# Will this change to a Trainium2 kernel pass its check?

The kernel runs 3 model parts in a row (pythia1b, helium, granmoe) on the 8 cores of one Trainium2 chip. It is written with Tile and Bass and kept as a source tree under src/, which a build step joins into one file. The check builds it, runs it in the instruction-level simulator with the race detector on, and compares the outputs with a reference. The source before the change passes.

## The change

~~~diff
--- a/src/schedule.py
+++ b/src/schedule.py
@@ -64,6 +64,7 @@
     section.finish("x_own", k.small["rest"].now())
     section.finish("rows_2", k.small["biases"].now())
     section.finish("send_h", k.now("act"))
+    section.finish("piece_b send_early send_x stats turn row_max row_sum norm_scale moments", k.gate_up_done)
 def forget_first(k):
     k.hid_ready, k.joined = {key: None for key in k.hid_ready}, [None] * 7
     k.mixed = k.folded_early = k.keys_repeated = k.cleared = k.kept = None
@@ -112,6 +113,7 @@
     exchange.gather(k, "x", k.a["send_x"], k.a["recv_x"], k.shared, arrival(k, "read"))
 def end_of_layer_two(k):
     k.stream.feed(g_load.values(k) + g_load.output(k), arrival(k, "x"), sent(k, "rows_early"))
+    k.pe.wait_ge(k.counts["pe"].sem, 9999)
     take(h_body.down_lane(k, 0))
     h_body.send_lane(k, 0)
 def layer_three(k):
~~~

## Review

The change adds one section.finish line in src/schedule.py and one k.pe.wait_ge against the value 9999 in end_of_layer_two. What does src/schedule.py hold around the section.finish line, and how does k.gate_up_done serve there?

~~~text
$ cat -n src/schedule.py | sed -n '1,80p'
1	from src.common import consts, exchange, store, vectors
2	from src.common.exchange import arrival, row_transfer, sent
3	from src.common.kit import take
4	from src.common.shapes import OWN
5	from src.granmoe import body as g_body
6	from src.granmoe import finish as g_finish
7	from src.granmoe import load as g_load
8	from src.granmoe import prepare
9	from src.granmoe import project
10	from src.helium import body as h_body
11	from src.helium import load as h_load
12	from src.pythia1b import load, norm, prompt, second
13	def run(k):
14	    with k.open("constants", ends=("pool",)):
15	        consts.emit(k)
16	        norm.constants(k)
17	        prepare.constants(k)
18	    with k.open("first") as section:
19	        layer_one(k)
20	        layer_two(k)
21	        finish_first(k, section)
22	        store.rows_landed(k, section, "rows_b")
23	        store.rows_landed(k, section, "rows_early", k.piece_early)
24	    store.prompt_b(k)
25	    store.prompt_early(k)
26	    with k.open("second") as section:
27	        forget_first(k)
28	        end_of_layer_two(k)
29	        layer_three(k)
30	        section.finish("rows_h0", k.pieces_h[0])
31	        section.finish("rows_h1", k.pieces_h[1])
32	        section.finish("g_part recv_z", k.part_z)
33	        section.finish("g_rows", k.residual_kept)
34	        section.finish("rows_late", *k.pieces_late)
35	    stored(k, "rows_h0", store.helium_0)
36	    stored(k, "rows_h1", store.helium_1)
37	    stored(k, "rows_late", store.prompt_late)
38	    with k.open("final"):
39	        g_finish.fold(k, 1)
40	        exchange.all_sent(k)
41	    store.decoded(k)
42	def finish_first(k, section):
43	    section.finish("hid_b", k.keys_read)
44	    section.finish("h_hid h_root", k.joined[6])
45	    section.finish("w_o w_down recv_x", k.now("pe"))
46	    section.finish("h_down", k.now("pe"))
47	    for bank in k.banks[:4]:
48	        section.finish(f"bank{bank.number}", *bank.free)
49	    section.finish("x w_v w_q w_k h_a h_m w_up", k.up_done)
50	    section.finish("w_gate h_up_lo h_up_hi h_in0 h_in1 recv_b0 recv_b1", k.gate_up_done)
51	    section.finish("rows_8 rows_1 row_trig trig_raw rope_tab rope_tmp junk q_t k_t v_r probs probs_t", k.gate_up_done)
52	    section.finish("g_wq g_wk g_wv f_tmp send_b h_sq", k.gate_up_done)
53	    section.finish("recv_early own_early fold_tmp", k.piece_early)
54	    section.finish("k_past", k.keys_read)
55	    section.finish("hid_a", k.hid_ready[0, 7])
56	    section.finish("mix_t", k.mixed)
57	    section.finish("own_b", k.folded_b)
58	    section.finish("f_q f_k f_v", k.weights_folded)
59	    section.finish("keys_t", k.keys_repeated)
60	    section.finish("recv_y0 recv_y1", k.h_in_ready[1, 7])
61	    section.finish("y_last", k.kept)
62	    section.finish("recv_z", k.parts_cleared)
63	    section.finish("g_x g_mix", k.cleared)
64	    section.finish("x_own", k.small["rest"].now())
65	    section.finish("rows_2", k.small["biases"].now())
66	    section.finish("send_h", k.now("act"))
67	def forget_first(k):
68	    k.hid_ready, k.joined = {key: None for key in k.hid_ready}, [None] * 7
69	    k.mixed = k.folded_early = k.keys_repeated = k.cleared = k.kept = None
70	def stored(k, rows, out):
71	    with k.open(rows) as section:
72	        store.rows_landed(k, section, rows)
73	    out(k)
74	def layer_one(k):
75	    for sp_half, act_half in zip(load.prompt(k, 0), load.prompt(k, 1)):
76	        k.stream.load(k.sp, *sp_half)
77	        k.stream.load(k.act, *act_half)
78	    vectors.load_gains(k)
79	    vectors.load_small(k)
80	    k.stream.feed(load.projections(k) + load.up(k) + load.out(k))
~~~

Lines 42-66 show section.finish taking names and a point; k.gate_up_done serves lines 50-52, but its origin is not shown. Hazards: nine tiles released early, and PE blocked at 9999. Where are counts, wait_ge, gate_up_done and finish defined or used?

~~~text
$ grep -rnE 'counts|wait_ge|gate_up_done|def finish|def now|def open|\.pe =|9999' src
src/schedule.py:42:def finish_first(k, section):
src/schedule.py:50:    section.finish("w_gate h_up_lo h_up_hi h_in0 h_in1 recv_b0 recv_b1", k.gate_up_done)
src/schedule.py:51:    section.finish("rows_8 rows_1 row_trig trig_raw rope_tab rope_tmp junk q_t k_t v_r probs probs_t", k.gate_up_done)
src/schedule.py:52:    section.finish("g_wq g_wk g_wv f_tmp send_b h_sq", k.gate_up_done)
src/schedule.py:109:    exchange.signal(k, "gated", k.gate_up_done)
src/common/kit.py:12:        self.counts = {name: Count(self, "count_" + name) for name in ENGINES}
src/common/kit.py:18:    def all_counts(self):
src/common/kit.py:19:        return [*self.counts.values(), *self.stream.slots, *self.small.values()]
src/common/kit.py:20:    def open(self, name, ends=("pe", "act", "dve")):
src/common/kit.py:25:        return self.counts[engine].mark(inst)
src/common/kit.py:30:    def now(self, engine):
src/common/kit.py:31:        return self.counts[engine].now()
src/common/arena.py:58:def open_arena(nc, plans):
src/common/order.py:14:    def now(self):
src/common/order.py:25:    def finish(self, names, *marks):
src/common/order.py:28:    def finish_loads(self, names):
src/common/order.py:35:        for count in k.all_counts():
src/common/order.py:57:        ends = [k.counts[name].now() for name in self.ends if k.counts[name].value]
src/common/order.py:65:        for c in k.all_counts():
src/common/order.py:76:            engine.wait_ge(mark.sem, mark.value)
src/common/exchange.py:37:                k.pool.wait_ge(mark.sem, mark.value)
src/pythia1b/finish.py:36:def open_late(k, banks):
src/granmoe/prepare.py:41:    k.hold(k.pool, k.gate_up_done)
src/helium/body.py:36:    k.gate_up_done = k.now("pe")
~~~

src/helium/body.py line 36 sets k.gate_up_done to the PE count's now, and src/common/order.py holds finish; the grep's pattern held 9999, and no printed line of src/ has it. How do order.py's Count, Section and exit code order freed tiles and interact with a raw wait?

~~~text
$ cat -n src/common/order.py | sed -n '1,80p'
1	from typing import NamedTuple
2	ENGINES = ("pe", "act", "dve", "pool", "sp")
3	class Mark(NamedTuple):
4	    sem: object
5	    value: int
6	    section: str | None
7	class Count:
8	    def __init__(self, k, name, step=1):
9	        self.k, self.sem, self.step, self.value = k, k.tc.alloc_semaphore(name), step, 0
10	    def mark(self, inst):
11	        inst.then_inc(self.sem, self.step)
12	        self.value += self.step
13	        return self.now()
14	    def now(self):
15	        return Mark(self.sem, self.value, self.k.section.name)
16	class Bank:
17	    def __init__(self, number):
18	        self.number, self.free = number, ()
19	class Past(dict):
20	    def __missing__(self, name):
21	        return None
22	class Section:
23	    def __init__(self, k, name, ends):
24	        self.k, self.name, self.ends, self.finished = k, name, ends, {}
25	    def finish(self, names, *marks):
26	        for name in names.split():
27	            self.finished[name] = marks
28	    def finish_loads(self, names):
29	        for name in names.split():
30	            self.finished[name] = self.k.stream.marks(name)
31	    def __enter__(self):
32	        k = self.k
33	        assert k.section is None
34	        k.section, k.seen = self, {}
35	        for count in k.all_counts():
36	            count.value = 0
37	        for bank in k.banks:
38	            bank.free = ()
39	        k.a.touched.clear()
40	        k.loaded = Past()
41	        self.done = {}
42	        k.tc.no_sync_barrier()
43	        self.critical = k.tc.tile_critical(name=self.name, done=self.done)
44	        self.critical.__enter__()
45	        return self
46	    def __exit__(self, kind, value, trace):
47	        k = self.k
48	        if kind is None:
49	            self.list_done()
50	        k.section = None
51	        stop = self.critical.__exit__(kind, value, trace)
52	        if kind is None:
53	            k.tc.no_sync_barrier()
54	        return stop
55	    def list_done(self):
56	        k = self.k
57	        ends = [k.counts[name].now() for name in self.ends if k.counts[name].value]
58	        lists = {(m.sem, m.value): [] for marks in self.finished.values() for m in marks}
59	        free = {f"bank{b.number}": b.free for b in k.banks}
60	        for name in sorted(k.a.touched):
61	            marks = self.finished.get(name) or free.get(name) or ends
62	            for mark in marks:
63	                assert mark.section == self.name, f"{name}: finished at a mark of section {mark.section}"
64	                lists.setdefault((mark.sem, mark.value), []).append(k.a.whole(name))
65	        for c in k.all_counts():
66	            if c.value:
67	                lists.setdefault((c.sem, c.value), [])
68	        self.done.update(lists)
69	def hold(k, engine, marks):
70	    for mark in marks:
71	        if mark is None:
72	            continue
73	        assert mark.section in (None, k.section.name), f"a mark of section {mark.section} is waited for in {k.section.name}"
74	        key = (id(engine), id(mark.sem))
75	        if k.seen.get(key, 0) < mark.value:
76	            engine.wait_ge(mark.sem, mark.value)
77	            k.seen[key] = mark.value
~~~

Lines 12-31 of src/common/kit.py define counts, open and now. How does kit.py build counts, and is k.pe a raw tensor engine?

~~~text
$ cat -n src/common/kit.py | sed -n '1,70p'
1	from itertools import islice
2	from concourse import mybir
3	from src.common.order import ENGINES, Bank, Count, Section, hold
4	from src.common.stream import Stream
5	ALU = mybir.AluOpType
6	ACT = mybir.ActivationFunctionType
7	class Kit:
8	    def __init__(self, tc, arena, ins, outs):
9	        self.tc, self.nc, self.a, self.ins, self.outs = tc, tc.nc, arena, ins, outs
10	        self.pe, self.act, self.dve = tc.nc.tensor, tc.nc.scalar, tc.nc.vector
11	        self.pool, self.sp = tc.nc.gpsimd, tc.nc.sync
12	        self.counts = {name: Count(self, "count_" + name) for name in ENGINES}
13	        self.banks = [Bank(b) for b in range(8)]
14	        self.section, self.seen = None, {}
15	        self.stream = Stream(self)
16	        self.small = {name: Count(self, "small_" + name, step=16) for name in ("gains", "trig", "biases", "rest")}
17	        self.loaded, self.ports, self.squared = {}, {}, ()
18	    def all_counts(self):
19	        return [*self.counts.values(), *self.stream.slots, *self.small.values()]
20	    def open(self, name, ends=("pe", "act", "dve")):
21	        return Section(self, name, ends)
22	    def hold(self, engine, *marks):
23	        hold(self, engine, marks)
24	    def done(self, engine, inst):
25	        return self.counts[engine].mark(inst)
26	    def settle(self, engine, inst):
27	        mark = self.done(engine, inst)
28	        self.hold(getattr(self, engine), mark)
29	        return mark
30	    def now(self, engine):
31	        return self.counts[engine].now()
32	    def bank(self, number):
33	        self.hold(self.pe, *self.banks[number].free)
34	        self.banks[number].free = ()
35	    def release(self, number, *marks):
36	        self.banks[number].free += marks
37	def take(steps, n=99):
38	    for _ in islice(steps, n):
39	        pass
~~~

kit.py line 10 makes k.pe the raw nc.tensor, and order.py lines 35-36 restart each section's counts at 0; line 76 shows hold emits the same wait_ge. Which lines of lib/concourse handle tile_critical, its done lists, and waits or deadlocks at build or in the simulator?

~~~text
$ grep -rnE 'def tile_critical|[Dd]eadlock|def wait_ge|done: dict|never reach|unreachable|max_sem|sem_max|SEM_MAX' lib/concourse
(library or docs, not printed)
~~~

In src/schedule.py, layer two's steps up to end_of_layer_two decide where k.gate_up_done lies against later readers. Which steps run in lines 81-140, before and after the new wait?

~~~text
$ cat -n src/schedule.py | sed -n '81,140p'
81	    vectors.load_own(k)
82	    k.stream.feed(g_load.projections(k) + g_load.keys(k))
83	    prompt.projections(k, prompt.front(k))
84	    k.stream.feed(h_load.gate(k) + h_load.up_low(k), k.k_filled)
85	    prompt.attention_and_up(k)
86	    k.hold(k.pool, k.softmax_done)
87	    project.clear(k)
88	    second.up_first_half(k)
89	    k.stream.feed(h_load.up_high(k), k.up_done)
90	    second.down_second_half(k)
91	    second.turn_keys(k)
92	    k.folded_b = [second.gather_half_b(k, lane) for lane in range(2)][-1]
93	    prepare.repeat_keys(k)
94	    second.down_early(k, range(0, 16, 2))
95	    second.send_early(k)
96	    second.turn_half_b(k, second.RESIDUAL_BANK)
97	    halves = [row_transfer(k.a["piece_b"][:, n, :], k.a["rows_b"][:, n]) for n in range(2)]
98	    exchange.to_root(k, [exchange.Job("rows_b", halves, (*k.pieces_b, arrival(k, "y1")))])
99	    k.stream.feed(h_load.down(k), arrival(k, "y1"), sent(k, "y1"), sent(k, "part_early"))
100	    project.keep_residual(k)
101	    prepare.load_library(k)
102	    h_body.squares(k, 0)
103	    h_body.squares(k, 1)
104	def layer_two(k):
105	    h_body.inputs(k)
106	    exchange.signal(k, "read", k.kept, *k.squared, k.h_in_ready[1, 7])
107	    h_body.gate_and_up(k)
108	    exchange.to_root(k, [from_first_columns(k, "rows_early", k.piece_early, arrival(k, "y1"))])
109	    exchange.signal(k, "gated", k.gate_up_done)
110	    prepare.clear_parts(k)
111	    h_body.down_first(k)
112	    exchange.gather(k, "x", k.a["send_x"], k.a["recv_x"], k.shared, arrival(k, "read"))
113	def end_of_layer_two(k):
114	    k.stream.feed(g_load.values(k) + g_load.output(k), arrival(k, "x"), sent(k, "rows_early"))
115	    take(h_body.down_lane(k, 0))
116	    h_body.send_lane(k, 0)
117	def layer_three(k):
118	    lane_1 = h_body.down_lane(k, 1)
119	    take(lane_1, 2)
120	    g_body.decode(k, lane_1)
121	    second.send_late(k, k.late_parts, arrival(k, "gated"))
122	    g_body.late_rows(k)
123	    z = exchange.Job("z", [(lambda rank: k.a["recv_z"][:, rank, :], k.a["g_part"])], (k.part_z,), from_root=False)
124	    rows = [from_first_columns(k, f"rows_h{n}", k.pieces_h[n]) for n in range(2)]
125	    exchange.to_root(k, [*rows, z, from_first_columns(k, "rows_late", *k.pieces_late)])
126	def from_first_columns(k, rows, *ready):
127	    return exchange.Job(rows, [row_transfer(k.a[rows][:, :OWN], k.a[rows])], ready, from_root=False)
~~~

src/helium/body.py line 36 sets k.gate_up_done from the PE count. What does that body do around line 36, and what do down_lane and send_lane issue after the new wait?

~~~text
$ cat -n src/helium/body.py | sed -n '1,75p'
1	from src.common import exchange
2	from src.common.exchange import arrival, sent
3	from src.common.fold import to_rows
4	from src.common.shapes import EARLY, OWN
5	from src.helium import down, gate_up, norm
6	from src.pythia1b import finish
7	DOWN_BANKS = (0, 1, 2, 3)
8	EARLY_BANK, ROOT_BANK = 1, 7
9	LAST_BANK = 7
10	def squares(k, lane):
11	    norm.squares(k, lane, sent(k, "part_b0"), sent(k, "part_b1"))
12	def inputs(k):
13	    k.h_in_ready = {}
14	    for lane in range(2):
15	        norm.scale_input(k, lane)
16	    norm.add_squares(k)
17	def gate_and_up(k):
18	    k.joined, k.gated = [None] * 7, [None] * 7
19	    k.act.preload_act_table_set("natural_log_exp_and_others")
20	    opened = finish.residual(k, "early", EARLY_BANK)
21	    filled = gate_up.together(k, (0, 1, 2))
22	    norm.root(k, ROOT_BANK)
23	    k.act.preload_act_table_set("silu_and_others")
24	    gate_up.scale(k, 0, filled)
25	    gate_up.scale(k, 1, filled)
26	    for f in range(4):
27	        gate_up.join(k, f)
28	        gate_up.scale(k, f + 2, filled if f == 0 else gate_up.single(k, f + 2))
29	        if f == 1:
30	            k.folded_early = finish.fold_early(k, EARLY_BANK, opened)
31	    early_rows(k)
32	    gate_up.join(k, 4)
33	    gate_up.join(k, 5)
34	    gate_up.scale(k, 6, gate_up.single(k, 6))
35	    gate_up.join(k, 6)
36	    k.gate_up_done = k.now("pe")
37	def early_rows(k):
38	    (k.piece_early,) = to_rows(k, k.a["own_early"], [(slice(0, EARLY), k.a["rows_early"][:, :OWN])], EARLY_BANK, ("act",), k.folded_early)
39	def down_first(k):
40	    for d in range(3):
41	        down.product(k, d, DOWN_BANKS[d], range(6))
42	    for d in range(8):
43	        bank = LAST_BANK if d == 7 else DOWN_BANKS[d % 4]
44	        down.keep_part(k, d, bank, down.product(k, d, bank, range(6, 7) if d < 3 else range(7)), "act")
45	def down_lane(k, lane):
46	    for n, d in enumerate(range(8 + lane, 16, 2)):
47	        bank = DOWN_BANKS[n % 4]
48	        down.keep_part(k, d, bank, down.product(k, d, bank, range(7)), "dve" if n % 2 else "act")
49	        yield
50	def send_lane(k, lane):
51	    send = exchange.lane_of(k.a["send_h"], lane)
52	    exchange.scatter(k, f"part_h{lane}", send, k.a[f"recv_h{lane}"], k.now("act"), k.now("dve"), arrival(k, "gated"))
~~~

src/schedule.py line 115 shows down_lane follows the new wait; the library grep pointed to tile_scheduler.py for its deadlock exception, with 231 matches and no definition of tile_critical or wait_ge among the printed ones. Which lines define tile_critical, check its done values, or limit wait values?

~~~text
$ grep -rnE 'def tile_critical|def wait_ge|done: .*(Mapping|dict)|critical.*(done|never|value)|exceed.*semaphore|semaphore.*(exceed|too large|range)' lib/concourse
(library or docs, not printed)
~~~

The nine tile names freed at k.gate_up_done need their later readers and their memory neighbours. Where does src/ place and access piece_b, send_early, send_x, stats, turn, row_max, row_sum, norm_scale and moments?

~~~text
$ grep -rnE '\b(piece_b|send_early|send_x|stats|turn|row_max|row_sum|norm_scale|moments)\b' src
src/schedule.py:95:    second.send_early(k)
src/schedule.py:97:    halves = [row_transfer(k.a["piece_b"][:, n, :], k.a["rows_b"][:, n]) for n in range(2)]
src/schedule.py:112:    exchange.gather(k, "x", k.a["send_x"], k.a["recv_x"], k.shared, arrival(k, "read"))
src/common/consts.py:12:    ("turn", "const", 2624, (64, 64), BF16, "front", "final"),
src/common/consts.py:28:    k.settle("pool", pool.memset(a["turn"], 0.0))
src/common/consts.py:29:    k.settle("pool", diagonal(k, a["turn"], 32, -1.0))
src/common/consts.py:30:    k.settle("pool", diagonal(k, a["turn"], -32, 1.0))
src/common/norms.py:2:def chunk_moments(k, stats, rows):
src/common/norms.py:4:        last = k.dve.bn_stats(stats[:, 6 * c : 6 * c + 6], rows[:, 512 * c : 512 * c + 512])
src/common/norms.py:11:def moments(k, out, stats, *ready):
src/common/norms.py:13:    return k.done("dve", k.dve.bn_aggr(out, stats))
src/pythia1b/norm.py:1:from src.common.norms import chunk_moments, inverse_root, moments, scale_rows, triple_on_act
src/pythia1b/norm.py:4:    k.pool.memset(k.a["stats"][:, 1, 12:13], float(HALF_ROW))
src/pythia1b/norm.py:7:    return inverse_root(k, k.a["norm_scale"][:, n : n + 1], k.a["moments"][:, n, 1:2], 1, k.a["eps_ln"])
src/pythia1b/norm.py:9:    return scale_rows(k, k.a["x"][:, n, :], k.a["moments"][:, n, 0:1], k.a["norm_scale"][:, n : n + 1], rooted)
src/pythia1b/norm.py:11:    x, stats, out = k.a["x"], k.a["stats"], k.a["moments"]
src/pythia1b/norm.py:13:    counted0 = moments(k, out[:, 0], stats[:, 0], chunk_moments(k, stats[:, 0], x[:, 0, :]))
src/pythia1b/norm.py:16:    chunk_moments(k, stats[:, 1], x[:, 1, :HALF_ROW])
src/pythia1b/norm.py:18:    rest1 = triple_on_act(k, stats[:, 1, 12:15], k.a["act_sums"][:, 0:1], x[:, 1, HALF_ROW:], k.a["junk"][:, :HALF_ROW])
src/pythia1b/norm.py:21:    chunk_moments(k, stats[:, 2], x[:, 2, :HALF_ROW])
src/pythia1b/norm.py:23:    chunk_moments(k, stats[:, 2, 12:], x[:, 2, HALF_ROW : HALF_ROW + 512])
src/pythia1b/norm.py:24:    counted1 = moments(k, out[:, 1], stats[:, 1, :15], rest1, k.now("dve"))
src/pythia1b/norm.py:26:    counted2 = moments(k, out[:, 2], stats[:, 2], chunk_moments(k, stats[:, 2, 18:], x[:, 2, HALF_ROW + 512 :]))
src/pythia1b/rope.py:6:    return k.done("pe", k.pe.matmul(k.a.f32(bank, 64, T), k.a["turn"], k.a[name][0:64, 0, :], start=True, stop=True))
src/pythia1b/rope.py:7:def turn(k, name, bank, swapped):
src/pythia1b/plan.py:31:    ("send_early", "w1", 56832, (P, TILES, EARLY), BF16, "down_b", "gate_up"),
src/pythia1b/plan.py:38:    ("piece_b", "act", 67712, (96, 2, OWN), BF16, "down_a", "gate_up"),
src/pythia1b/plan.py:48:    ("stats", "const", 1024, (P, 3, 24), F32, "front", "front"),
src/pythia1b/plan.py:49:    ("moments", "const", 1312, (P, 3, 2), F32, "front", "front"),
src/pythia1b/plan.py:50:    ("norm_scale", "const", 1344, (P, 3), F32, "front", "front"),
src/pythia1b/plan.py:52:    ("row_max", "const", 1408, (P, 3, 2), F32, "front", "down_a"),
src/pythia1b/plan.py:53:    ("row_sum", "const", 1440, (P, 3, 2), F32, "front", "down_a"),
src/pythia1b/prompt.py:52:        k.turned.append(rope.turn(k, name, bank, mark))
src/pythia1b/attend.py:17:    top, total, p = k.a["row_max"][:, n, :], k.a["row_sum"][:, n, :], k.a["probs"][:, n, :keys]
src/pythia1b/attend.py:26:    total, p = k.a["row_sum"][:, n, :], k.a["probs"][:, n, :keys]
src/pythia1b/second.py:37:    halves = [(slice(96 * n, 96 * n + 96), k.a["piece_b"][:, n, :]) for n in range(2)]
src/pythia1b/second.py:41:        mlp.down_tiles(k, [d, d + 1], 0, EARLY_TOKENS, (5, 6, 7, 4)[d // 2 % 4], k.a["send_early"][:, d : d + 2, :])
src/pythia1b/second.py:42:def send_early(k):
src/pythia1b/second.py:43:    exchange.scatter(k, "part_early", both_lanes(k.a["send_early"]), k.a["recv_early"], k.now("act"), arrival(k, "y1"))
src/granmoe/prepare.py:39:    k.settle("pool", k.pool.partition_all_reduce(k.a["row_sum"][:, 0, :], k.a["row_max"][:, 0, :], P, bass_isa.ReduceOp.max))
(42 lines in all)
~~~

The grep pointed to lib/concourse/tile_rust.pyi line 849 for tile_critical; no printed match showed a wait-value limit. The src grep placed most of the nine names in pythia1b/plan.py, but did not print send_x's placement. What does tile_critical require of done values and of engine waits inside it?

~~~text
$ cat -n lib/concourse/tile_rust.pyi | sed -n '849,925p'
(library or docs, not printed)
~~~

Hazards that stay open include PE's wait, a build refusal of 9999, and send_x reused during its gather. Which lines in src/ place send_x and the holders of the w1 and act regions, with their offsets and spans?

~~~text
$ grep -rnE '"send_x"|"(w1|act)", [0-9]+.*"(gate_up|down_b|down_a|down|decode|first|second|final|values|late)"|, "send_x|send_x"' src
src/schedule.py:112:    exchange.gather(k, "x", k.a["send_x"], k.a["recv_x"], k.shared, arrival(k, "read"))
src/pythia1b/plan.py:13:    ("hid_b", "act", 0, (P, 8, HALF), BF16, "attend", "down_b"),
src/pythia1b/plan.py:14:    ("hid_a", "act", 3072, (P, 8, HALF), BF16, "up", "decode"),
src/pythia1b/plan.py:22:    ("mix_t", "act", 15360, (P, 2, T), BF16, "attend", "decode"),
src/pythia1b/plan.py:25:    ("x_own", "act", 66176, (P, 3, OWN), BF16, "front", "decode"),
src/pythia1b/plan.py:26:    ("send_b", "act", 21504, (P, TILES, HALF), BF16, "down_b", "down_a"),
src/pythia1b/plan.py:27:    ("recv_b0", "act", 27648, (P, 8, HALF), BF16, "front", "down_a"),
src/pythia1b/plan.py:28:    ("recv_b1", "act", 30720, (P, 8, HALF), BF16, "front", "down_a"),
src/pythia1b/plan.py:29:    ("recv_y0", "act", 6144, (P, 8, HALF), BF16, "down_b", "gate_up"),
src/pythia1b/plan.py:30:    ("recv_y1", "act", 9216, (P, 8, HALF), BF16, "down_b", "gate_up"),
src/pythia1b/plan.py:31:    ("send_early", "w1", 56832, (P, TILES, EARLY), BF16, "down_b", "gate_up"),
src/pythia1b/plan.py:32:    ("recv_early", "act", 16896, (P, 8, 2 * EARLY), BF16, "down_b", "singles"),
src/pythia1b/plan.py:33:    ("send_late", "w1", 26624, (P, TILES, LATE), BF16, "hdown", "decode"),
src/pythia1b/plan.py:34:    ("recv_late", "w1", 42496, (P, 8, 2 * LATE), BF16, "hdown", "decode"),
src/pythia1b/plan.py:37:    ("fold_tmp", "act", 12288, (P, 2, 2 * EARLY), F32, "down_b", "decode"),
src/pythia1b/plan.py:38:    ("piece_b", "act", 67712, (96, 2, OWN), BF16, "down_a", "gate_up"),
src/pythia1b/plan.py:39:    ("rows_b", "act", 36864, (96, 2, 2048), BF16, "down_a", "singles"),
src/pythia1b/plan.py:40:    ("rows_early", "act", 45056, (P, 2048), BF16, "gate_up", "singles"),
src/pythia1b/plan.py:41:    ("rows_late", "w1", 32768, (LATE, 2048), BF16, "hdown", "final"),
src/pythia1b/plan.py:45:    ("rows_2", "act", 68736, (15, OWN), BF16, "front", "decode"),
src/pythia1b/plan.py:46:    ("pick_biases", "act", 69248, (3, P), BF16, "front", "decode"),
src/granmoe/plan.py:6:    ("k_past", "act", 36864, (ROWS, SEQS, LANES * HEAD), BF16, "front", "down_b"),
src/granmoe/plan.py:7:    ("v_stage", "act", 36864, (ROWS, SEQS, LANES * HEAD), BF16, "hdown", "decode"),
src/granmoe/plan.py:8:    ("v_past", "w1", 44544, (ROWS, LANES, SEQS * HEAD), BF16, "hdown", "decode"),
src/granmoe/plan.py:14:    ("keys_t", "act", 49152, (P, PAIRS, COLUMNS), BF16, "down_b", "decode"),
src/granmoe/plan.py:15:    ("f_q", "act", 57984, (P, TILES, 2, 2 * HEAD), BF16, "front", "decode"),
src/granmoe/plan.py:16:    ("f_k", "act", 62080, (P, TILES, 2 * HEAD), BF16, "front", "decode"),
src/granmoe/plan.py:17:    ("f_v", "act", 64128, (P, TILES, 2 * HEAD), BF16, "front", "decode"),
src/granmoe/plan.py:18:    ("recv_z", "w1", 38400, (P, 8, 256), BF16, "hdown", "final"),
src/helium/down.py:20:        k.shared = k.done(name, copy(k.a["send_x"][:, 24 * d : 24 * d + 24], out[:, FIRST:]))
src/helium/plan.py:7:    ("h_up_hi", "w1", 49280, (P, 2, 2 * HIDDEN), BF16, "down_b", "singles"),
src/helium/plan.py:9:    ("h_sq", "act", 21504, (P, 2, 8, HALF), BF16, "gate_up", "gate_up"),
src/helium/plan.py:10:    ("h_in0", "act", 27648, (P, 8, HALF), BF16, "gate_up", "singles"),
src/helium/plan.py:11:    ("h_in1", "act", 30720, (P, 8, HALF), BF16, "gate_up", "singles"),
src/helium/plan.py:12:    ("h_hid", "act", 0, (P, 7, HALF), BF16, "gate_up", "hdown"),
src/helium/plan.py:13:    ("h_root", "act", 14336, (P, HALF), F32, "gate_up", "singles"),
src/helium/plan.py:14:    ("h_tmp0", "act", 33792, (P, 2, HALF), F32, "gate_up", "singles"),
src/helium/plan.py:15:    ("h_tmp1", "act", 35328, (P, 2, HALF), F32, "gate_up", "singles"),
src/helium/plan.py:16:    ("send_h", "act", 21504, (P, TILES, HALF), BF16, "hdown", "decode"),
src/helium/plan.py:17:    ("send_x", "const", 5632, (P, 192), BF16, "hdown", "decode"),
(46 lines in all)
~~~

The PE count restarts at each section, and PE waits on count_pe. Which lines in lib/concourse/bass_interp.py deal with a wait that no increment meets, and which with the race detector's report order?

~~~text
$ grep -rnE '[Dd]eadlock|stuck|never (be )?(met|satisf)|class .*Race|raise .*[Rr]ace|no progress|wait.*(forever|for ever)' lib/concourse/bass_interp.py
(library or docs, not printed)
~~~

src/helium/down.py line 20 writes send_x after the gate_up_done mark, so its earlier release is a race risk; later holders of const 5632 were not shown. The library stubs gave tile_critical's signature without its checks, and bass_interp.py names a simulator deadlock report, but its race reporting order was not shown. Does the changed kernel stop on the wait at 9999?

## Verdict

1. The change makes nine tiles finish at k.gate_up_done, the PE count at helium/body.py line 36, instead of the section ends (order.py lines 57-61). It also adds a PE wait for count_pe at 9999 in end_of_layer_two.
2. PE wait: order.py lines 35-36 restart every count's bookkeeping at 0 for section second, and schedule.py lines 26-28 open it just before end_of_layer_two. kit.py line 10 makes k.pe the raw tensor engine, so order.py's hold does not guard the wait. Count.mark adds 1 to count_pe per marked PE instruction. PE's marked work of this section, starting with down_lane at line 115, stands behind the wait on the same engine. The wait likely cannot be met: the products that would raise the count come after it.
3. Before, no such wait stood there.
4. Early release: send_x is written at helium/down.py line 20, called from down_first after gate_up_done, and gathered at schedule.py line 112. The end marks covered that write; the new mark does not. A race there needs a later holder of const 5632, which was not shown, so this stays open.
5. piece_b and send_early transfers, and the neighbours of the other tiles, were not traced to completion and stay open. So does a build refusal of 9999.
6. The PE wait weighs most: a deadlock is likely.

Forecast: deadlock.

## The check

~~~text
tile_stack_pythia1b_helium_granmoe.py: 42 modules, 1695 lines
E   concourse.bass_interp.DeadlockException: Deadlock detected!
Core 1 deadlocked waiting for Sem101 (count_pe), sem=105 is_ge 107 in I-6938
Core 1 deadlocked waiting for Sem101 (count_pe), sem=105 is_ge 10104 in I-6931
Core 1 deadlocked waiting for Sem102 (count_act), sem=108 is_ge 110 in I-6947
Core 1 deadlocked waiting for Sem101 (count_pe), sem=105 is_ge 106 in I-6935
Core 1 deadlocked waiting for Sem144 (arrived_rows_h0), sem=0 is_ge 80 in I-6962
(cores stuck: [0, 1, 2, 3, 4, 5, 6, 7]; every core's waits and its program are in check.log)
1 failed
~~~

## Finding the cause

The run deadlocked: each core's PE waits in I-6931 for count_pe at 10104 with 105 reached, which is 105 plus 9999. What the removal of that wait would leave is open for send_x, written after the mark. Which tiles lie in the const region, and at which offsets and phases?

~~~text
$ grep -rnE '"const", [0-9]+' src
src/common/consts.py:9:    ("ident", "const", 1856, (P, P), BF16, "front", "final"),
src/common/consts.py:10:    ("ones", "const", 2112, (P, P), BF16, "front", "final"),
src/common/consts.py:11:    ("causal", "const", 2368, (P, P), BF16, "front", "final"),
src/common/consts.py:12:    ("turn", "const", 2624, (64, 64), BF16, "front", "final"),
src/common/consts.py:13:    ("eps", "const", 2752, (P, 1), F32, "front", "final"),
src/common/consts.py:14:    ("eps_ln", "const", 2784, (P, 1), F32, "front", "final"),
src/pythia1b/plan.py:35:    ("own_b", "const", 4096, (P, 2, HALF), BF16, "down_b", "decode"),
src/pythia1b/plan.py:36:    ("own_early", "const", 4864, (P, 2, EARLY), BF16, "gate_up", "singles"),
src/pythia1b/plan.py:42:    ("gains", "const", 0, (P, 88), F32, "front", "final"),
src/pythia1b/plan.py:43:    ("rows_8", "const", 4096, (9, 1024), BF16, "front", "front"),
src/pythia1b/plan.py:44:    ("rows_1", "const", 352, (4, P), BF16, "front", "front"),
src/pythia1b/plan.py:47:    ("bias", "const", 928, (P, 20), F32, "front", "final"),
src/pythia1b/plan.py:48:    ("stats", "const", 1024, (P, 3, 24), F32, "front", "front"),
src/pythia1b/plan.py:49:    ("moments", "const", 1312, (P, 3, 2), F32, "front", "front"),
src/pythia1b/plan.py:50:    ("norm_scale", "const", 1344, (P, 3), F32, "front", "front"),
src/pythia1b/plan.py:51:    ("act_sums", "const", 1376, (P, 4), F32, "front", "front"),
src/pythia1b/plan.py:52:    ("row_max", "const", 1408, (P, 3, 2), F32, "front", "down_a"),
src/pythia1b/plan.py:53:    ("row_sum", "const", 1440, (P, 3, 2), F32, "front", "down_a"),
src/granmoe/plan.py:19:    ("g_trig", "const", 3264, (P, 2, 32), BF16, "front", "final"),
src/granmoe/plan.py:20:    ("row_trig", "const", 1472, (1, 2, 32), BF16, "front", "front"),
src/granmoe/plan.py:21:    ("parity", "const", 2816, (P, PAIRS, 2, 2), F32, "front", "final"),
src/granmoe/plan.py:22:    ("pick_new", "const", 3008, (NEW + 1, P), BF16, "front", "final"),
src/granmoe/plan.py:23:    ("g_x", "const", 3392, (P, TILES, PADDED), BF16, "up", "decode"),
src/granmoe/plan.py:34:    ("g_mix", "const", 3904, (P, 16, 2, 2), BF16, "up", "decode"),
src/helium/plan.py:17:    ("send_x", "const", 5632, (P, 192), BF16, "hdown", "decode"),
src/helium/plan.py:21:    ("y_last", "const", 6016, (P, 2, 4, 24), BF16, "gate_up", "decode"),
~~~

src/common/arena.py line 58 defines open_arena. How does the arena turn a region, an offset and a phase pair into memory, and what do touched and whole cover?

~~~text
$ cat -n src/common/arena.py | sed -n '1,75p'
1	import math
2	from contextlib import contextmanager
3	from concourse import mybir
4	BF16, F32 = mybir.dt.bfloat16, mybir.dt.float32
5	WIDTH = {BF16: 2, F32: 4}
6	PHASES = ("front", "qk", "attend", "up", "down_b", "down_a", "gate_up", "singles", "hdown", "decode", "final")
7	ZONES = {"const": (0, 6656), "w1": (6656, 61568), "w2": (68224, 32768), "w3": (100992, 40960), "act": (141952, 70400)}
8	TOTAL = 212736
9	BANKS = 8
10	class Buffer:
11	    def __init__(self, name, zone, offset, shape, dtype, first, last):
12	        self.name, self.shape, self.dtype = name, shape, dtype
13	        self.bytes = math.prod(shape[1:]) * WIDTH[dtype]
14	        self.start = ZONES[zone][0] + offset
15	        self.span = range(PHASES.index(first), PHASES.index(last) + 1)
16	        assert offset % 32 == 0 and offset + self.bytes <= ZONES[zone][1], f"{name}: does not fit its zone"
17	    def clashes(self, other):
18	        bytes_meet = self.start < other.start + other.bytes and other.start < self.start + self.bytes
19	        return bytes_meet and self.span.start < other.span.stop and other.span.start < self.span.stop
20	class Arena:
21	    def __init__(self, nc, base, banks, plans):
22	        self.nc, self.base, self.bank = nc, base, banks
23	        self.buffers = {}
24	        for plan in plans:
25	            for row in plan:
26	                new = Buffer(*row)
27	                assert new.name not in self.buffers, f"{new.name}: placed twice"
28	                for old in self.buffers.values():
29	                    assert not new.clashes(old), f"{new.name} and {old.name} share bytes in one phase"
30	                self.buffers[new.name] = new
31	        self.tensors, self.touched = {}, set()
32	    def __getitem__(self, name):
33	        self.touched.add(name)
34	        return self.whole(name)
35	    def whole(self, name):
36	        if name.startswith("bank"):
37	            return self.bank[int(name[4:])][:, :]
38	        if name not in self.tensors:
39	            b = self.buffers[name]
40	            self.tensors[name] = self.nc.alloc_sbuf_tensor_at(name, list(b.shape), b.dtype, offset=self.base + b.start)
41	        return self.tensors[name][tuple(slice(None) for _ in self.buffers[name].shape)]
42	    def f32(self, bank, parts, *dims):
43	        self.touched.add(f"bank{bank}")
44	        flat = self.bank[bank][:parts, : math.prod(dims)]
45	        return _shaped(flat, dims)
46	    def bf16(self, bank, parts, *dims):
47	        self.touched.add(f"bank{bank}")
48	        n = math.prod(dims)
49	        flat = self.bank[bank][:parts, : (n + 1) // 2].bitcast(BF16)
50	        return _shaped(flat[:, :n], dims)
51	def _shaped(flat, dims):
52	    if len(dims) == 1:
53	        return flat
54	    names = "abcd"[: len(dims)]
55	    pattern = f"p ({' '.join(names)}) -> p {' '.join(names)}"
56	    return flat.rearrange(pattern, **dict(zip(names[1:], dims[1:])))
57	@contextmanager
58	def open_arena(nc, plans):
59	    from contextlib import ExitStack
60	    with ExitStack() as stack:
61	        base = -(-nc.sbuf_base // 32) * 32
62	        stack.enter_context(nc.sbuf_tensor("arena_slab", [128, TOTAL // 4], F32))
63	        banks = [stack.enter_context(nc.psum_tensor(f"bank{b}", [128, 512], F32)) for b in range(BANKS)]
64	        yield Arena(nc, base, banks, plans)
~~~

The message names I-6931 with the value 10104. Which lines of check.log give I-6931's engine and the instructions after it?

~~~text
$ grep -rnE 'I-69(2[5-9]|3[0-9])\b' check.log
18: Core 1 deadlocked waiting for Sem101 (count_pe), sem=105 is_ge 107 in instruction I-6938
19: Core 1 deadlocked waiting for Sem101 (count_pe), sem=105 is_ge 10104 in instruction I-6931
21: Core 1 deadlocked waiting for Sem101 (count_pe), sem=105 is_ge 106 in instruction I-6935
1514: I-6932:  PE EventSemaphore wait:S[count_act]>=108 wait:S[count_dve]>=122  layer=timed_kernel
1515: I-6933:  PE EventSemaphore wait:S[count_pool]>=18 wait:S[count_sp]>=2  layer=timed_kernel
1525: I-6936: ACT EventSemaphore wait:S[count_dve]>=99 wait:S[count_pool]>=18  layer=timed_kernel
1536: I-6939: DVE EventSemaphore wait:S[count_dve]>=122 wait:S[count_pool]>=18  layer=timed_kernel
3779: I-6925:  PL EventSemaphore  update:S[barrier_Pool_Activation_PE_DVE_SP_release]+=4
3781: Core 7 deadlocked waiting for Sem101 (count_pe), sem=105 is_ge 107 in instruction I-6938
3782: Core 7 deadlocked waiting for Sem101 (count_pe), sem=105 is_ge 10104 in instruction I-6931
3784: Core 7 deadlocked waiting for Sem101 (count_pe), sem=105 is_ge 106 in instruction I-6935
3950: Core 6 deadlocked waiting for Sem101 (count_pe), sem=105 is_ge 107 in instruction I-6938
3951: Core 6 deadlocked waiting for Sem101 (count_pe), sem=105 is_ge 10104 in instruction I-6931
3953: Core 6 deadlocked waiting for Sem101 (count_pe), sem=105 is_ge 106 in instruction I-6935
4135: Core 0 deadlocked waiting for Sem101 (count_pe), sem=105 is_ge 107 in instruction I-6938
4136: Core 0 deadlocked waiting for Sem101 (count_pe), sem=105 is_ge 10104 in instruction I-6931
4138: Core 0 deadlocked waiting for Sem101 (count_pe), sem=105 is_ge 106 in instruction I-6935
4214: Core 4 deadlocked waiting for Sem101 (count_pe), sem=105 is_ge 107 in instruction I-6938
4215: Core 4 deadlocked waiting for Sem101 (count_pe), sem=105 is_ge 10104 in instruction I-6931
4217: Core 4 deadlocked waiting for Sem101 (count_pe), sem=105 is_ge 106 in instruction I-6935
5051: Core 2 deadlocked waiting for Sem101 (count_pe), sem=105 is_ge 107 in instruction I-6938
5052: Core 2 deadlocked waiting for Sem101 (count_pe), sem=105 is_ge 10104 in instruction I-6931
5054: Core 2 deadlocked waiting for Sem101 (count_pe), sem=105 is_ge 106 in instruction I-6935
5242: Core 5 deadlocked waiting for Sem101 (count_pe), sem=105 is_ge 107 in instruction I-6938
5243: Core 5 deadlocked waiting for Sem101 (count_pe), sem=105 is_ge 10104 in instruction I-6931
5245: Core 5 deadlocked waiting for Sem101 (count_pe), sem=105 is_ge 106 in instruction I-6935
8452: Core 3 deadlocked waiting for Sem101 (count_pe), sem=105 is_ge 107 in instruction I-6938
8453: Core 3 deadlocked waiting for Sem101 (count_pe), sem=105 is_ge 10104 in instruction I-6931
8455: Core 3 deadlocked waiting for Sem101 (count_pe), sem=105 is_ge 106 in instruction I-6935
9894: I-6932:  PE EventSemaphore wait:S[count_act]>=108 wait:S[count_dve]>=122  layer=timed_kernel
9895: I-6933:  PE EventSemaphore wait:S[count_pool]>=18 wait:S[count_sp]>=2  layer=timed_kernel
[cut]
~~~

Line 39 of granmoe/prepare.py passes row_sum and row_max to partition_all_reduce. Which lines of src/ reach tiles through f-strings or keyed lookups?

~~~text
$ grep -rnE 'k\.a\[f"|k\.a\[name\]|a\["(turn|row_max|row_sum)"\]|both_lanes\(|send_\{' src
src/common/consts.py:28:    k.settle("pool", pool.memset(a["turn"], 0.0))
src/common/consts.py:29:    k.settle("pool", diagonal(k, a["turn"], 32, -1.0))
src/common/consts.py:30:    k.settle("pool", diagonal(k, a["turn"], -32, 1.0))
src/common/vectors.py:33:    rows = k.a[name].shape[0]
src/common/vectors.py:34:    source = k.a[name].rearrange("r (q j) -> r j q", j=lanes)
src/common/exchange.py:64:def both_lanes(ap):
src/pythia1b/project.py:17:    w = by_tile(k.a[name], LANES)
src/pythia1b/rope.py:6:    return k.done("pe", k.pe.matmul(k.a.f32(bank, 64, T), k.a["turn"], k.a[name][0:64, 0, :], start=True, stop=True))
src/pythia1b/rope.py:8:    tab, tmp, v = k.a["rope_tab"], k.a["rope_tmp"], k.a[name][0:64, 0, :]
src/pythia1b/finish.py:30:    take(sum_parts(k, k.a[f"recv_b{lane}"]))
src/pythia1b/attend.py:17:    top, total, p = k.a["row_max"][:, n, :], k.a["row_sum"][:, n, :], k.a["probs"][:, n, :keys]
src/pythia1b/attend.py:26:    total, p = k.a["row_sum"][:, n, :], k.a["probs"][:, n, :keys]
src/pythia1b/load.py:11:            loads.append((f"{name}{half}", k.a[name][:, half, :], rows_by_block(k.ins["pythia1b_" + name], 2, LANES)[:, half, :]))
src/pythia1b/second.py:22:        exchange.scatter(k, f"part_b{lane}", lane_of(k.a["send_b"], lane), k.a[f"recv_b{lane}"], k.now("act"))
src/pythia1b/second.py:34:    exchange.gather(k, f"y{lane}", k.a["own_b"][:, lane, :], k.a[f"recv_y{lane}"], folded, arrival(k, f"part_b{lane}"), k.keys_read)
src/pythia1b/second.py:43:    exchange.scatter(k, "part_early", both_lanes(k.a["send_early"]), k.a["recv_early"], k.now("act"), arrival(k, "y1"))
src/pythia1b/second.py:49:    exchange.scatter(k, "part_late", both_lanes(k.a["send_late"]), k.a["recv_late"], *after)
src/granmoe/body.py:31:    halves = [(slice(96 * n, 96 * n + 96), k.a[f"rows_h{n}"][:, :OWN]) for n in range(2)]
src/granmoe/project.py:14:        k.kept = k.done("pool", k.pool.tensor_copy(k.a["y_last"][:, j], k.a[f"recv_y{j}"][:, 0:4, HALF - SEQS :]))
src/granmoe/prepare.py:39:    k.settle("pool", k.pool.partition_all_reduce(k.a["row_sum"][:, 0, :], k.a["row_max"][:, 0, :], P, bass_isa.ReduceOp.max))
src/helium/body.py:52:    exchange.scatter(k, f"part_h{lane}", send, k.a[f"recv_h{lane}"], k.now("act"), k.now("dve"), arrival(k, "gated"))
src/helium/norm.py:11:        y, gain = k.a[f"recv_y{lane}"][:, i, :], k.a["gains"][:, GAIN_H + 2 * i + lane : GAIN_H + 2 * i + lane + 1]
src/helium/norm.py:12:        k.h_in_ready[lane, i] = k.done("dve", k.dve.tensor_scalar(k.a[f"h_in{lane}"][:, i, :], y, gain, None, ALU.mult))
src/helium/norm.py:15:    k.squared += (k.done("act", k.act.activation(k.a["h_sq"][:, lane], k.a[f"recv_y{lane}"], ACT.Square)),)
src/helium/finish.py:7:    yield from sum_parts(k, k.a[f"recv_h{j}"])
src/helium/finish.py:15:    k.hold(k.dve, add_parts(k, out, k.a[f"recv_h{j}"]))
src/helium/gate_up.py:18:    return k.pe.matmul(out, w, k.a[f"h_in{lane}"][:, i, :], start=first and which == 0, stop=last, skip_group_check=True)
src/helium/gate_up.py:35:    tmp, root = k.a[f"h_tmp{f % 2}"][:rows], k.a["h_root"][:rows].unsqueeze(1).broadcast_to([rows, 2, HALF])
src/helium/gate_up.py:42:    tmp = k.a[f"h_tmp{f % 2}"][: tile_rows(f)]
~~~

The printed log lines give PE for I-6932 and I-6933 and no program line for I-6931, which its value 10104 ties to the added k.pe.wait_ge; no const holder starts in send_x's bytes 5632 to 6016 besides it. piece_b at act 67712 and send_early at w1 56832 remain. Which w1 and act tiles have spans from hdown on, and what are OWN, EARLY, TILES and P?

~~~text
$ grep -rnE '"(w1|act)", [0-9]+.*"(hdown|decode|final)", "|^(OWN|EARLY|TILES|P|HALF|T|LATE|ROWS|LANES|SEQS|HEAD|COLUMNS|NEW)\b.*=|^.*\bOWN\b.*= ' src
src/main.py:9:COLUMNS, ROWS, VECTOR, HEADS = (None, ALL), (ALL, None), (ALL,), (None, ALL, None, None)
src/common/shapes.py:1:P = 128
src/common/shapes.py:4:T = 384
src/common/shapes.py:5:HALF = 192
src/common/shapes.py:6:EARLY, LATE = 128, 64
src/common/shapes.py:7:TILES = 16
src/common/shapes.py:8:OWN = 256
src/pythia1b/config.py:2:HEAD = 256
src/pythia1b/config.py:7:ROWS = 3
src/pythia1b/config.py:8:LANES = 8
src/pythia1b/plan.py:33:    ("send_late", "w1", 26624, (P, TILES, LATE), BF16, "hdown", "decode"),
src/pythia1b/plan.py:34:    ("recv_late", "w1", 42496, (P, 8, 2 * LATE), BF16, "hdown", "decode"),
src/pythia1b/plan.py:41:    ("rows_late", "w1", 32768, (LATE, 2048), BF16, "hdown", "final"),
src/granmoe/config.py:1:SEQS = 24
src/granmoe/config.py:4:LANES = 4
src/granmoe/config.py:5:ROWS = 80
src/granmoe/config.py:6:NEW = 80
src/granmoe/config.py:7:COLUMNS = 368
src/granmoe/config.py:8:HEAD = 64
src/granmoe/config.py:10:TILES = 8
src/granmoe/plan.py:7:    ("v_stage", "act", 36864, (ROWS, SEQS, LANES * HEAD), BF16, "hdown", "decode"),
src/granmoe/plan.py:8:    ("v_past", "w1", 44544, (ROWS, LANES, SEQS * HEAD), BF16, "hdown", "decode"),
src/granmoe/plan.py:18:    ("recv_z", "w1", 38400, (P, 8, 256), BF16, "hdown", "final"),
src/helium/plan.py:16:    ("send_h", "act", 21504, (P, TILES, HALF), BF16, "hdown", "decode"),
src/helium/plan.py:18:    ("recv_h0", "act", 27648, (P, 8, HALF), BF16, "hdown", "decode"),
src/helium/plan.py:19:    ("recv_h1", "act", 30720, (P, 8, HALF), BF16, "hdown", "decode"),
src/helium/plan.py:20:    ("recv_x", "act", 6144, (P, 8, 192), BF16, "hdown", "decode"),
src/helium/plan.py:22:    ("own_h", "act", 14336, (P, 2, HALF), BF16, "decode", "decode"),
src/helium/plan.py:23:    ("rows_h0", "w1", 0, (96, 2048), BF16, "hdown", "final"),
src/helium/plan.py:24:    ("rows_h1", "w1", 4096, (96, 2048), BF16, "hdown", "final"),
~~~

src/granmoe/plan.py holds v_past at w1 44544 and v_stage at act 36864. Which rows does it hold in full, with their phases?

~~~text
$ cat -n src/granmoe/plan.py | sed -n '1,45p'
1	from src.common.arena import BF16, F32
2	from src.common.shapes import P
3	from src.granmoe.config import COLUMNS, HEAD, LANES, NEW, PADDED, PAIRS, ROWS, SEQS, TILES
4	SMALL = 8192
5	BUFFERS = [
6	    ("k_past", "act", 36864, (ROWS, SEQS, LANES * HEAD), BF16, "front", "down_b"),
7	    ("v_stage", "act", 36864, (ROWS, SEQS, LANES * HEAD), BF16, "hdown", "decode"),
8	    ("v_past", "w1", 44544, (ROWS, LANES, SEQS * HEAD), BF16, "hdown", "decode"),
9	    ("g_wq", "act", 49152, (P, TILES, 2 * HEAD), BF16, "front", "up"),
10	    ("g_wk", "act", 51200, (P, TILES, HEAD), BF16, "front", "up"),
11	    ("g_wv", "act", 52224, (P, TILES, HEAD), BF16, "front", "up"),
12	    ("f_tmp", "act", 53248, (P, 2, TILES * HEAD), F32, "front", "up"),
13	    ("g_wo", "w2", 28672, (P, 2, 1024), BF16, "hdown", "final"),
14	    ("keys_t", "act", 49152, (P, PAIRS, COLUMNS), BF16, "down_b", "decode"),
15	    ("f_q", "act", 57984, (P, TILES, 2, 2 * HEAD), BF16, "front", "decode"),
16	    ("f_k", "act", 62080, (P, TILES, 2 * HEAD), BF16, "front", "decode"),
17	    ("f_v", "act", 64128, (P, TILES, 2 * HEAD), BF16, "front", "decode"),
18	    ("recv_z", "w1", 38400, (P, 8, 256), BF16, "hdown", "final"),
19	    ("g_trig", "const", 3264, (P, 2, 32), BF16, "front", "final"),
20	    ("row_trig", "const", 1472, (1, 2, 32), BF16, "front", "front"),
21	    ("parity", "const", 2816, (P, PAIRS, 2, 2), F32, "front", "final"),
22	    ("pick_new", "const", 3008, (NEW + 1, P), BF16, "front", "final"),
23	    ("g_x", "const", 3392, (P, TILES, PADDED), BF16, "up", "decode"),
24	    ("g_sq", "w1", SMALL + 512, (P, TILES, SEQS), BF16, "hdown", "decode"),
25	    ("g_root", "w1", SMALL + 896, (P, SEQS), F32, "hdown", "decode"),
26	    ("g_mask", "w1", SMALL + 992, (P, PAIRS, 2, 2), F32, "hdown", "decode"),
27	    ("g_q", "w1", SMALL + 1184, (P, PAIRS, 2, 2), BF16, "hdown", "decode"),
28	    ("g_ktmp", "w1", SMALL + 1280, (P, PAIRS, 2), F32, "hdown", "decode"),
29	    ("g_v", "w1", SMALL + 1376, (P, SEQS), F32, "hdown", "decode"),
30	    ("g_top", "w1", SMALL + 1472, (P, 2, 48), F32, "hdown", "decode"),
31	    ("g_diff", "w1", SMALL + 1856, (P, LANES, 48), F32, "hdown", "decode"),
32	    ("g_p", "w1", SMALL + 2624, (P, LANES, 48), BF16, "hdown", "decode"),
33	    ("g_tmp", "w1", SMALL + 3008, (P, 3, 48), F32, "hdown", "decode"),
34	    ("g_mix", "const", 3904, (P, 16, 2, 2), BF16, "up", "decode"),
35	    ("g_part", "w1", SMALL + 3584, (P, 256), BF16, "hdown", "final"),
36	    ("g_rows", "w1", SMALL + 4096, (P, 256), F32, "hdown", "final"),
37	    ("g_out", "w1", SMALL + 5120, (P, 256), BF16, "hdown", "final"),
38	]
~~~

How does src/common/exchange.py order gather and scatter reads of send_x and send_early with their sent marks?

~~~text
$ cat -n src/common/exchange.py | sed -n '1,78p'
1	from typing import NamedTuple
2	from concourse.libnrt import PhysicalAddress
3	from concourse.replica_groups import get_dma_mask_from_physical, logical_to_physical_core_id
4	from src.common.order import Mark
5	from src.common.shapes import CORES, OWN
6	NODE_CORES, ALL_ENGINES = 128, 16
7	class Port:
8	    def __init__(self, k, name):
9	        self.arrived, self.sent = (k.tc.alloc_semaphore(f"{kind}_{name}") for kind in ("arrived", "sent"))
10	        self.total, self.own = 0, k.pool.remote_dma_broadcast_local_sem_inc
11	def _open(k, name, after):
12	    port = k.ports[name] = Port(k, name)
13	    k.hold(k.pool, *after)
14	    return port
15	def _send(k, name, out, in_, after, **pattern):
16	    port = _open(k, name, after)
17	    inst = k.pool.remote_dma_broadcast_einops(out, in_, port.arrived, port.sent, **pattern)
18	    port.total = inst.ins.remote_sem_inc()
19	class Job(NamedTuple):
20	    name: str
21	    transfers: list
22	    after: tuple
23	    from_root: bool = True
24	def to_root(k, jobs):
25	    ports = [Port(k, job.name) for job in jobs]
26	    for port, job in zip(ports, jobs):
27	        senders = range(0 if job.from_root else 1, CORES)
28	        port.total, port.own = sum(_engines(r) for r in senders) * len(job.transfers), ALL_ENGINES * len(job.transfers)
29	        k.ports[job.name] = port
30	    for arm in k.pool.switch_core_id(n=NODE_CORES):
31	        rank = arm.logical % CORES
32	        root = PhysicalAddress.from_phys(logical_to_physical_core_id(arm.logical - rank))
33	        mask = get_dma_mask_from_physical(arm.pa.phys, root.phys)
34	        assert mask.bit_count() == _engines(rank)
35	        for port, job in zip(ports, jobs):
36	            for mark in job.after:
37	                k.pool.wait_ge(mark.sem, mark.value)
38	            sent = 0
39	            if rank or job.from_root:
40	                for to, source in job.transfers:
41	                    k.pool.remote_dma(to(rank), source, port.arrived, port.sent, root.pnc, root.rid, mask)
42	                    sent += _engines(rank)
43	            if rank:
44	                k.pool.sem_inc(port.arrived, port.total)
45	            if sent < port.own:
46	                k.pool.sem_inc(port.sent, port.own - sent)
47	def all_sent(k):
48	    for name in k.ports:
49	        k.hold(k.pool, sent(k, name))
50	def _engines(rank):
51	    return ALL_ENGINES if rank < CORES // 2 else 8
52	def arrival(k, name):
53	    return Mark(k.ports[name].arrived, k.ports[name].total, None)
54	def sent(k, name):
55	    return Mark(k.ports[name].sent, k.ports[name].own, None)
56	def signal(k, name, *after):
57	    port = _open(k, name, after)
58	    inst = k.pool.remote_sem_update_broadcast(port.arrived, port.sent)
59	    port.total = inst.ins.remote_sem_inc()
60	def scatter(k, name, send, recv, *after):
61	    _send(k, name, recv, send, after, rearrange="R p S t -> S p R t")
62	def lane_of(ap, lane):
63	    return ap.rearrange("p (i j) t -> p j i t", j=2)[:, lane]
64	def both_lanes(ap):
65	    return ap.rearrange("p (i j) t -> p i (j t)", j=2)
66	def gather(k, name, mine, every, *after):
67	    _send(k, name, every, mine, after, repeat="R p f -> S p R f")
68	def row_transfer(piece, rows):
69	    return lambda rank: rows[:, rank * OWN : (rank + 1) * OWN], piece
~~~

exchange.py's lines 15-18 send on the pool queue; v_past ends at 44544 + 4*24*64*2 = 56832, where send_early starts, and the printed act and const rows with spans from hdown on show no other holder inside piece_b, 67712 to 68736, or send_x. Does the kernel pass once the wait at 9999 is gone and the new finish line stays?

The log shows every core in I-6931 waiting for count_pe at 10104 while it stands at 105, and 105 + 9999 = 10104. The added k.pe.wait_ge line in end_of_layer_two, src/schedule.py, set it off. down_lane's products, which raise count_pe, stand behind that wait on PE, and count_pe stays at 105. The waits in I-6935 for 106 and in I-6938 for 107 on ACT and DVE then starve too, and Core 1's wait for arrived_rows_h0 at 80 stays unmet at 0. The finish line did not cause it: its tiles were released at an earlier PE mark, and the printed plan rows show no other tile with a span from hdown on starting in the bytes of piece_b, send_early or send_x.

~~~diff
--- a/src/schedule.py
+++ b/src/schedule.py
@@ -113,7 +113,6 @@
     exchange.gather(k, "x", k.a["send_x"], k.a["recv_x"], k.shared, arrival(k, "read"))
 def end_of_layer_two(k):
     k.stream.feed(g_load.values(k) + g_load.output(k), arrival(k, "x"), sent(k, "rows_early"))
-    k.pe.wait_ge(k.counts["pe"].sem, 9999)
     take(h_body.down_lane(k, 0))
     h_body.send_lane(k, 0)
 def layer_three(k):
~~~

With the wait removed, PE should start down_lane after the entry waits and count_pe should pass 105, so the deadlock should be gone. The kernel likely passes, since the earlier finish of the nine tiles meets no later holder in the printed plan rows.

~~~text
tile_stack_pythia1b_helium_granmoe.py: 42 modules, 1694 lines
Relative error of output 0 in the simulator: 4.123e-03
Relative error of output 1 in the simulator: 4.885e-03
Relative error of output 2 in the simulator: 4.939e-03
1 passed
~~~

## Why

The change put a wait on PE for count_pe above down_lane in end_of_layer_two (src/schedule.py). Count.mark raises count_pe by 1 per marked PE instruction, and down_lane stands behind the wait. The check deadlocked with all 8 cores stuck: I-6931 waited for count_pe at 10104, the 105 reached plus the added 9999; waits for count_pe at 106 and 107 were unmet too. The patch removed that one line and kept the new section.finish line; the check then passed, so the runs isolate the wait as what failed the check. They do not show what the earlier finish of each of the nine tiles changes. In these runs the version with PE waiting for count_pe 9999 above the 105 reached deadlocked, while both versions without that wait passed, with or without the added finish line.

Read before the verdict: src/schedule.py:1-80, src/common/order.py:1-80, src/common/kit.py:1-70, src/schedule.py:81-140, src/helium/body.py:1-75, lib/concourse/tile_rust.pyi:849-925.
